# Will this change to a Trainium2 kernel pass its check?

The kernel runs 3 model parts in a row (persimmon, moonl, qwen317) on the 8 cores of one Trainium2 chip. It is written with Tile and Bass and kept as a source tree under src/, which a build step joins into one file. The check builds it, runs it in the instruction-level simulator with the race detector on, and compares the outputs with a reference. The source before the change passes.

## The change

~~~diff
--- a/src/common/exchange.py
+++ b/src/common/exchange.py
@@ -41,6 +41,12 @@
                 masks = [get_cc_xor_peer_info(first + r, r).peer_dma_mask for r in range(1, CORES)]
                 count = sum(engines(m, i).bit_count() for m in masks for i in range(len(pages)))
                 self.call.wait_inc(sem, count, acquire=[page[:] for page, _ in pages])
+    def to_all(self, pages):
+        for page, rows in pages:
+            self.stack_rows(page[:], rows)
+    def store_whole(self, out, pages, tiles):
+        for t, (page, _) in zip(tiles, pages):
+            self.job.sp.dma_start(out[128 * t : 128 * t + 128, :], page[:])
     def store(self, out, pages, tiles):
         for t, (page, rows) in zip(tiles, pages):
             self.job.sp.dma_start(out[128 * t : 128 * t + 16, :], rows)
--- a/src/common/products.py
+++ b/src/common/products.py
@@ -11,15 +11,15 @@
         for k in range(blocks):
             last = pe.matmul(bank.f32[:tokens, :], rows(k), weights(k, cut), start=k == 0, stop=k == blocks - 1)
         full = job.P.tick(last)
+        if ahead:
+            hold(job.dve, full)
+            early = ahead(n, bank.f32)
+            hold(job.act, early)
         if n % 2:
             hold(job.dve, full)
-            if ahead:
-                job.dve.tensor_copy(*ahead(n, bank.f32))
             bank.free = job.V.tick(job.dve.tensor_copy(out[:, cut], bank.f32[:tokens, :]))
         else:
             hold(job.act, full)
-            if ahead:
-                job.act.activation(*ahead(n, bank.f32), Act.Copy)
             bank.free = job.A.tick(job.act.activation(out[:, cut], bank.f32[:tokens, :], Act.Copy))
         marks.append(bank.free)
     return marks, full
--- a/src/ending.py
+++ b/src/ending.py
@@ -29,18 +29,11 @@
             copy()
     x.gather(m.group1[:], own[:])
     with job.section():
-        gate_up.blocks(0, range(0, 2))
-        middle.split_tokens(job, normed)
-        gate_up.blocks(0, range(2, 3))
+        gate_up.blocks(0, range(0, 3))
         summed = middle.sum_rows(job, 2, m.ring(4, 5, 6, 7))
-    x.stack_rows(m.splits[:].rearrange("p j n -> p (j n)"), m.split_rows[16:32].rearrange("p j n -> p (j n)"))
-    with job.section():
         gated = gate_up.blocks(0, range(3, HIDDEN_BLOCKS))
         job.result([m.group0], [gated])
-        arrived = gate_up.blocks(1, range(1))
-        qwen317_plan.load_output(job, [arrived])
-        qwen317_plan.load_values(job, [arrived])
-        gate_up.blocks(1, range(1, 2))
+        gate_up.blocks(1, range(2))
         normed = middle.norm_rows(job, middle.root(job, summed))
         gated = gate_up.blocks(1, range(2, HIDDEN_BLOCKS))
         job.result([m.group1], [gated])
@@ -51,17 +44,26 @@
     x.gather(m.group2[:], own[:])
     down(4, 0, 1)
     with job.section():
-        gate_up.blocks(2, range(1))
-        enter.columns(job, m.recv5, m.splits, m.banks[6])
+        arrived = gate_up.blocks(2, range(1))
+        qwen317_plan.load_values(job, [arrived])
+        qwen317_plan.load_output(job, [arrived])
+        enter.columns(job, m.recv5, m.banks[6])
         gate_up.blocks(2, range(1, 2))
         enter.measure(job, m.banks[7])
-        read = project.project(job, m.banks[5])
+        project.project(job, m.banks[5])
+        tail.rows_out(job, 0, m.ring(6, 7))
+        attend.turn(job, flip_bank)
+        tail.rows_out(job, 1, m.ring(6, 7))
+    tiles, pages = tail.pages(job, (0, 1))
+    x.to_first(pages)
+    with job.tc.If(job.rank < 1):
+        x.store(job.outs[1], pages, tiles)
+    with job.section():
         gated = gate_up.blocks(2, range(2, HIDDEN_BLOCKS))
         job.result([m.group2], [gated])
         job.act.preload_act_table_set("natural_log_exp_and_others")
-        scored = attend.scores(job, m.banks[6], flip_bank)
-        finish.clear(job, [read])
-        softened = attend.soften(job, m.banks[6], scored)
+        scored = attend.scores(job, m.banks[5])
+        softened = attend.soften(job, m.banks[5], scored)
         divided = attend.divide(job, softened)
     down(2)
     with job.section():
@@ -69,23 +71,16 @@
     down(3)
     with job.section():
         mixed = attend.values(job, m.banks[7])
-        tail.rows_out(job, 0, banks)
-        finish.product(job, mixed, m.banks[5])
-    x.gather(m.partials3[:], m.y3[:].rearrange("p (k c) -> p k c", k=1))
+        finish.product(job, mixed, banks)
+    x.stack_rows(m.partials3[:], m.y3[:])
     with job.section():
-        tail.rows_out(job, 1, banks)
-    early = tail.pages(job, (0, 1))
-    x.to_first(early[1])
+        tail.rows_out(job, 2, m.ring(4, 5, 6))
+    tiles, pages = tail.pages(job, (2,))
+    x.to_all(pages)
     with job.section():
-        tail.rows_out(job, 2, banks)
-    late = tail.pages(job, (2,))
-    x.to_first(late[1])
-    with job.section():
-        copies = enter.pick(job, m.recv5, m.splits, banks)
-        finish.tokens(job, copies, m.banks[6])
-        finish.total(job, m.partials3, m.banks[6])
+        copies = enter.pick(job, m.recv5, banks)
+        finish.total(job, m.partials3, copies, m.ring(4, 5, 6, 7))
     with job.tc.If(job.rank < 1):
-        for tiles, pages in (early, late):
-            x.store(job.outs[1], pages, tiles)
+        x.store_whole(job.outs[1], pages, tiles)
         finish.store(job)
 
--- a/src/moonl/attention.py
+++ b/src/moonl/attention.py
@@ -28,10 +28,10 @@
         return self.mem.wo2[:, block, cut]
 def silence_copy(job):
     m = job.mem
-    job.touch(m.wo2, m.odd_flag)
+    job.touch(m.wo2, m.core_flags)
     hold(job.pool, job.wo2_mark, job.flag_mark)
     rows = m.wo2[:, 0, :]
-    job.wo2_ready = job.G.tick(job.pool.tensor_scalar(rows, rows, m.odd_flag[:], None, mybir.AluOpType.mult))
+    job.wo2_ready = job.G.tick(job.pool.tensor_scalar(rows, rows, m.core_flags[:, 0:1], None, mybir.AluOpType.mult))
 def begin(job, marks):
     return Attention(job, View(job, marks))
 
--- a/src/moonl/middle.py
+++ b/src/moonl/middle.py
@@ -43,15 +43,4 @@
     marks, job.normed2_read = flip_rows(job, block, rows, BLOCKS, banks, out, gain, None, normed, keep)
     job.result([out], marks)
     return out
-def split_tokens(job, summed):
-    m, act, dve = job.mem, job.act, job.dve
-    job.touch(m.res21)
-    hold(act, *summed)
-    src = m.res21[:].rearrange("r (p k) -> r k p", k=16)
-    runs = [m.split_rows[:, j, :].rearrange("r (k p) -> r k p", k=16) for j in range(2)]
-    high = job.A.tick(act.activation(runs[0], src, Act.Copy))
-    hold(dve, high)
-    low = job.V.tick(dve.tensor_tensor(runs[1], src, runs[0], Op.subtract))
-    job.tail_marks[1] = [*job.tail_marks[1], low]
-    job.result([m.split_rows], [low])
 
--- a/src/moonl/mlp.py
+++ b/src/moonl/mlp.py
@@ -37,13 +37,17 @@
     m = job.mem
     job.touch(m.hid2T, m.wdn2)
     if tokens is not None:
-        job.touch(tokens)
+        job.touch(tokens, m.res21, m.core_flags)
+        hold(job.dve, job.flag_mark)
     rows = lambda k: m.hid2T[:, k, HIDDEN_PLACES[tile], :]
     weights = lambda k, cut: m.wdn2[:, k, cut]
     last = slice(96, 128)
     def ahead(n, chunk):
         runs = tokens[last, :].rearrange("r (k p) -> r p k", k=16)[:, 32 * n : 32 * n + 32]
-        return runs, chunk[last, :].rearrange("r (p k) -> r p k", k=16)
+        columns = lambda ap: ap.rearrange("r (p k) -> r p k", k=16)
+        owned = columns(m.res21[:, 512 * n : 512 * n + 512])
+        add = job.dve.scalar_tensor_tensor(runs, owned, m.core_flags[:32, 1:2], columns(chunk[last, :]), Op.mult, Op.add)
+        return job.V.tick(add)
     chunks, wait = range(WIDTH // 512), (wait, *job.wdn2_marks)
     return partial_sums(job, banks, rows, HIDDEN_BLOCKS, weights, chunks, out, wait, ahead=None if tokens is None else ahead)
 
--- a/src/moonl/plan.py
+++ b/src/moonl/plan.py
@@ -2,6 +2,7 @@
 import numpy as np
 from src.common import attend
 from src.common.arena import BF16, F32
+from src.qwen317.config import SOURCE
 EIGHT, FOUR = ("core_a", "core_b", "hbm"), ("core_a", "core_b")
 SHARDS = {
     "moonl_w_q": (None, FOUR),
@@ -49,7 +50,7 @@
     put("room3", (128, 8), F32, 210816, (5, 11))
     put("own_angles", (48, 2, 2, 32), BF16, 210848, (1, 7))
     put("angles2", (128, 2, 5, 32), BF16, 211104, (1, 7))
-    put("odd_flag", (128, 1), F32, 211744, (0, 8))
+    put("core_flags", (128, 2), F32, 211744, (0, 10))
     put("qrz", (128, 2, 5, 128), BF16, 122880, (7, 8))
     put("wide_angles", (128, 2, 5, 128), BF16, 176896, (5, 7))
     put("latp", (128, 3, 5, 128), BF16, 173056, (7, 7))
@@ -58,8 +59,6 @@
     put("qraw", (128, 384), BF16, 138496, (7, 7))
     for name, rows, at in (("00", 32, 77824), ("11", 32, 80896), ("21", 16, 83968), ("20", 48, 87040)):
         put(f"yrows{name}", (rows, 1536), BF16, at, (11, 11))
-    put("split_rows", (32, 2, 1536), BF16, 98304, (9, 9))
-    put("splits", (128, 2, 1536), BF16, 173056, (9, 11))
     put("token_rows", (128, 1536), BF16, 43008, (9, 10))
     for t in range(5):
         put(f"leaf{t}", (128, 1536), BF16, {0: 24576, 1: 27648, 4: 30720, 2: 139264, 3: 142336}[t], (10, 11) if t in (0, 1, 4) else (11, 11))
@@ -68,7 +67,7 @@
         put(f"silu{i}", (128, 384), F32, 162816 + 8192 * i, (9, 10))
 def load_projections(job, after):
     m, ins, load = job.mem, job.ins, job.stream.load
-    job.touch(m.wq2, m.wkv, m.wlift, m.angles2, m.own_angles, m.odd_flag)
+    job.touch(m.wq2, m.wkv, m.wlift, m.angles2, m.own_angles, m.core_flags)
     odd = job.rank % 2
     by_block = lambda name: ins[f"moonl_{name}"].rearrange("(k p) c -> p k c", p=128)
     job.wkv_mark = load(m.wkv[:], by_block("w_kv"), after)
@@ -86,8 +85,9 @@
             half, at = t // 3, 16 * (t % 3)
             own = src[bass.ds(job.rank * 16 + 128 * t, 16), :]
             job.angle2_marks.append(load(m.own_angles[at : at + 16, half, j, :], own))
-    flags = job.nc.inline_tensor(np.repeat(np.array([[1.0], [0.0]], np.float32), 128, axis=1), name="odd_flags")
-    job.flag_mark = load(m.odd_flag[:], flags[bass.ds(odd, 1), :].rearrange("o p -> p o"))
+    values = [[1.0 - core % 2, 1.0 if core == SOURCE else 0.0] for core in range(8)]
+    flags = job.nc.inline_tensor(np.repeat(np.array(values, np.float32)[:, None], 128, axis=1), name="core_flags")
+    job.flag_mark = load(m.core_flags[:], flags[bass.ds(job.rank, 1)].rearrange("o p f -> p (o f)"))
 def load_attention(job, after):
     m, odd = job.mem, job.rank % 2
     job.touch(m.wo2)
--- a/src/qwen317/attend.py
+++ b/src/qwen317/attend.py
@@ -8,18 +8,21 @@
     flat = dst.rearrange("p b c -> p (b c)")
     places = bass.AP(tensor=flat.tensor, offset=flat.offset, ap=[flat.ap[0], [34, SEQUENCES], [1, GROUP]])
     return job.dve.tensor_copy(places, src.rearrange("p (b g) -> p b g", g=GROUP))
-def scores(job, bank, flip_bank):
+def turn(job, flip_bank):
     m, pe, dve = job.mem, job.pe, job.dve
-    job.touch(m.qkr3, m.spread_q, m.kcache, m.junk3, m.stats3, m.table16, bank.pair, flip_bank.pair)
+    job.touch(m.qkr3, m.spread_q, m.junk3, m.stats3, m.table16, flip_bank.pair)
     hold(pe, job.qk3_ready, flip_bank.free)
     flipped = job.P.tick(pe.transpose(flip_bank.b16[:, :ROWS], m.qkr3[:, 0, :], job.ident[:ROWS, :ROWS]))
     hold(dve, flipped, job.cleared)
-    flip_bank.free = job.V.tick(spread(job, m.spread_q[:], flip_bank.b16[:, :ROWS]))
+    flip_bank.free = job.spread3_ready = job.V.tick(spread(job, m.spread_q[:], flip_bank.b16[:, :ROWS]))
     hold(dve, job.qk3_ready)
     product = job.V.tick(dve.tensor_tensor(m.junk3[:], m.qkr3[:, 0, :], m.qkr3[:, 1, :], Op.mult))
     hold(dve, product)
     job.new_score = job.V.tick(dve.tensor_reduce(m.stats3[:, 6:7], m.junk3[:], AX.X, Op.add))
-    hold(pe, flip_bank.free, bank.free, *job.key_marks)
+def scores(job, bank):
+    m, pe = job.mem, job.pe
+    job.touch(m.spread_q, m.kcache, bank.pair)
+    hold(pe, job.spread3_ready, bank.free, *job.key_marks)
     for b in range(SEQUENCES):
         last = pe.matmul(bank.f32[:ROWS, :], m.spread_q[:, b, :], m.kcache[:, b, :], start=b == 0, stop=b == SEQUENCES - 1)
     return job.P.tick(last)
@@ -58,7 +61,7 @@
     flip_bank.free = job.pT3_ready = V.tick(dve.tensor_copy(m.pT3[:], flip_bank.b16[:, : ROWS * PAST_BLOCKS]))
 def values(job, bank):
     m, pe = job.mem, job.pe
-    job.touch(m.pT3, m.new3, m.vcache, m.v3, m.spread_o, bank.pair)
+    job.touch(m.pT3, m.new3, m.vcache, m.v3, bank.pair)
     hold(pe, job.pT3_ready, job.new3_ready, bank.free, *job.vcache_marks)
     out = bank.f32[:HEAD, :ROWS]
     pe.matmul(out, m.v3[:], m.new3[:], start=True, stop=False)
@@ -67,7 +70,7 @@
             at = ROWS * j + GROUP * b
             ends = b == SEQUENCES - 1 and j == PAST_BLOCKS - 1
             last = pe.matmul(out[:, GROUP * b : GROUP * b + GROUP], m.vcache[:, b, j, :], m.pT3[:, at : at + GROUP], start=False, stop=ends)
-    hold(job.dve, job.P.tick(last), job.output_cleared)
-    bank.free = job.V.tick(finish.spread(job, out))
+    hold(job.dve, job.P.tick(last))
+    bank.free = finish.heads(job, out)
     return bank.free
 
--- a/src/qwen317/enter.py
+++ b/src/qwen317/enter.py
@@ -2,41 +2,34 @@
 from src.common.norms import inverse_root
 from src.common.order import hold
 from src.common.tables import adder
-from src.qwen317.config import BLOCKS, EPS, GROUP, ROWS, SEQUENCES, SOURCE, WIDTH
+from src.qwen317.config import BLOCKS, EPS, GROUP, ROWS, SEQUENCES, WIDTH
 Op, Act = mybir.AluOpType, mybir.ActivationFunctionType
 RUN = 1536 // BLOCKS
-PIECES = ((slice(0, RUN), RUN), (slice(RUN, 128), 128 - RUN))
 def selections(job):
     m = job.mem
     job.touch(m.twice3, m.ones3, m.table16)
-    chosen = job.ident[:, SEQUENCES * SOURCE : SEQUENCES * SOURCE + SEQUENCES], adder(job, 0, SEQUENCES)
-    for j, columns in enumerate(chosen):
-        twice = m.twice3[:, j, :].rearrange("p (b g) -> p b g", g=GROUP)
-        job.pool.tensor_copy(twice, columns.unsqueeze(2).broadcast_to([128, SEQUENCES, GROUP]))
+    twice = m.twice3[:].rearrange("p (b g) -> p b g", g=GROUP)
+    job.pool.tensor_copy(twice, adder(job, 0, SEQUENCES).unsqueeze(2).broadcast_to([128, SEQUENCES, GROUP]))
     job.pool.memset(m.ones3[:], 1.0)
-def add(job, sources, bank, first=False, last=False):
-    m, pe = job.mem, job.pe
-    for k in range(BLOCKS):
-        for part, n in PIECES:
-            out, cut = bank.f32[part, ROWS * k : ROWS * k + ROWS], slice(RUN * k, RUN * k + n)
-            for j, (rows, which) in enumerate(sources):
-                start, stop = first and k == j == 0, last and k == BLOCKS - 1 and j == len(sources) - 1
-                end = pe.matmul(out, rows[:, cut], m.twice3[:, which, :], start=start, stop=stop)
-    return job.P.tick(end)
-def columns(job, stacked, splits, bank):
+def columns(job, stacked, bank):
     m, pe, act, dve, V = job.mem, job.pe, job.act, job.dve, job.V
     job.touch(m.x3T, m.h3T, m.squares3, m.twice3, m.width_gain3, bank.pair)
     hold(pe, job.turn3_ready, bank.free)
-    add(job, [(splits[:, j], 0) for j in range(2)], bank, first=True)
-    read = add(job, [(stacked, 1)], bank, last=True)
-    job.result([stacked, splits], [read])
+    for k in range(BLOCKS):
+        out, cut = bank.f32[:RUN, ROWS * k : ROWS * k + ROWS], slice(RUN * k, RUN * k + RUN)
+        last = pe.matmul(out, stacked[:, cut], m.twice3[:], start=k == 0, stop=k == BLOCKS - 1)
+    read = job.P.tick(last)
+    job.result([stacked], [read])
+    flat = m.x3T[:].rearrange("p k i -> p (k i)")
+    hold(act, read)
+    copied = job.A.tick(act.activation(flat[:RUN, :], bank.f32[:RUN, :], Act.Copy))
     hold(dve, read, *job.small3_marks)
-    flat = m.x3T[:].rearrange("p k i -> p (k i)")
-    bank.free = V.tick(dve.tensor_copy(flat, bank.f32))
-    hold(dve, bank.free)
+    again = V.tick(dve.tensor_copy(flat[RUN:, :], bank.f32[: 128 - RUN, :]))
+    hold(dve, copied, again)
+    bank.free = copied
     gain = m.width_gain3[:].unsqueeze(2).broadcast_to([128, BLOCKS, ROWS])
     job.h3_ready = V.tick(dve.tensor_tensor(m.h3T[:], m.x3T[:], gain, Op.mult))
-    hold(act, bank.free)
+    hold(act, again)
     job.squares3_ready = job.A.tick(act.activation(m.squares3[:], m.x3T[:], Act.Square))
 def measure(job, bank):
     m, pe, dve, V = job.mem, job.pe, job.dve, job.V
@@ -49,7 +42,7 @@
     bank.free = scaled = inverse_root(job, s(1), bank.f32[:ROWS, 0:1], 1.0 / WIDTH, EPS, job.P.tick(last))
     hold(dve, scaled, *job.small3_marks)
     job.pick3_ready = V.tick(dve.tensor_scalar(m.stats3[:, 13:15], m.pick[:, 0:2], s(1), None, Op.mult))
-def pick(job, stacked, splits, banks):
+def pick(job, stacked, banks):
     m, pe, copies = job.mem, job.pe, []
     job.touch(m.x3, m.twice3)
     order = m.x3[:].rearrange("b (p k) -> b k p", k=BLOCKS)
@@ -58,9 +51,7 @@
         job.touch(bank.pair)
         hold(pe, bank.free)
         out = bank.f32[:ROWS, : 4 * RUN]
-        for j in range(2):
-            pe.matmul(out, m.twice3[:, 0, :], splits[:, j, cut], start=j == 0, stop=False)
-        read = job.P.tick(pe.matmul(out, m.twice3[:, 1, :], stacked[:, cut], start=False, stop=True))
+        read = job.P.tick(pe.matmul(out, m.twice3[:], stacked[:, cut], start=True, stop=True))
         dst, src = order[:, 4 * i : 4 * i + 4], out.rearrange("b (k p) -> b k p", p=RUN)
         if i % 2:
             hold(job.act, read)
@@ -69,6 +60,6 @@
             hold(job.dve, read)
             bank.free = job.V.tick(job.dve.tensor_copy(dst, src))
         copies.append(bank.free)
-    job.result([stacked, splits], [read])
+    job.result([stacked], [read])
     return copies
 
--- a/src/qwen317/finish.py
+++ b/src/qwen317/finish.py
@@ -1,48 +1,39 @@
-import concourse.bass as bass
 from concourse import mybir
 from src.common.order import hold
-from src.qwen317.config import GROUP, SEQUENCES
-Op, Act = mybir.AluOpType, mybir.ActivationFunctionType
-PARTS, PART = 8, 256
-def clear(job, after):
-    m, pool = job.mem, job.pool
-    job.touch(m.spread_o)
-    hold(pool, *after)
-    job.output_cleared = job.G.tick(pool.memset(m.spread_o[:], 0.0))
-def spread(job, src):
-    flat = job.mem.spread_o[:].rearrange("p g n c -> p (g n c)")
-    steps = [[128 * PARTS, GROUP], [128 + SEQUENCES, PARTS], [1, SEQUENCES]]
-    places = bass.AP(tensor=flat.tensor, offset=flat.offset, ap=[flat.ap[0], *steps])
-    heads = src.rearrange("p (b g) -> p g b", g=GROUP).unsqueeze(2).broadcast_to([128, GROUP, PARTS, SEQUENCES])
-    return job.dve.tensor_copy(places, heads)
-def product(job, mixed, bank):
-    m, pe = job.mem, job.pe
-    job.touch(m.spread_o, m.wo3, m.y3, bank.pair)
-    hold(pe, mixed, job.wo3_mark, bank.free)
-    out, ends = bank.f32[:, :PART], GROUP * PARTS - 1
-    for g in range(GROUP):
-        for n in range(PARTS):
-            at = g * PARTS + n
-            last = pe.matmul(out, m.spread_o[:, g, n, :], m.wo3[:, g, PART * n : PART * n + PART], start=at == 0, stop=at == ends)
-    hold(job.dve, job.P.tick(last))
-    bank.free = job.V.tick(job.dve.tensor_copy(m.y3[:], out))
-    job.result([m.y3], [bank.free])
-def tokens(job, copies, bank):
-    m, pe = job.mem, job.pe
-    job.touch(m.x3, m.place3, bank.pair)
-    hold(pe, bank.free, job.turn3_ready, *copies)
-    for n in range(PARTS):
-        at = PART * n % 1536
-        pe.matmul(bank.f32[:, :PART], m.place3[:, 112 - 16 * n : 240 - 16 * n], m.x3[:, at : at + PART], start=n == 0, stop=False)
-def total(job, received, bank):
-    m, pe, dve = job.mem, job.pe, job.dve
-    job.touch(m.table16, m.y2, bank.pair)
-    for r in range(8):
-        last = pe.matmul(bank.f32[:, :PART], job.ident, received[:, r, 0, :], start=False, stop=r == 7)
-    read = job.P.tick(last)
-    hold(dve, read)
-    bank.free = job.V.tick(dve.tensor_copy(m.y2[:], bank.f32[:, :PART]))
-    job.result([m.y2, received], [bank.free, read])
+from src.common.products import partial_sums
+from src.common.tables import adder
+from src.qwen317.config import GROUP, SEQUENCES, WIDTH
+Act = mybir.ActivationFunctionType
+CHUNKS = range(WIDTH // 512)
+def heads(job, src):
+    job.touch(job.mem.heads3)
+    return job.V.tick(job.dve.tensor_copy(job.mem.heads3[:], src.rearrange("p (b g) -> p g b", g=GROUP)))
+def product(job, mixed, banks):
+    m = job.mem
+    job.touch(m.heads3, m.wo3, m.y3)
+    rows, weights = (lambda g: m.heads3[:, g, :]), (lambda g, cut: m.wo3[:, g, cut])
+    marks, _ = partial_sums(job, banks, rows, GROUP, weights, CHUNKS, m.y3, (mixed, job.wo3_mark), SEQUENCES)
+    job.result([m.y3], marks)
+def total(job, received, copies, banks):
+    m, pe, used = job.mem, job.pe, [banks.next() for _ in CHUNKS]
+    job.touch(m.x3, m.halves3, m.table16, m.y2, *(b.pair for b in used))
+    hold(pe, job.turn3_ready, *copies)
+    for n, bank in zip(CHUNKS, used):
+        hold(pe, bank.free)
+        at = 512 * n % 1536
+        pe.matmul(bank.f32[:SEQUENCES, :], m.halves3[:], m.x3[:, at : at + 512], start=True, stop=False)
+    marks = []
+    for n, bank in zip(CHUNKS, used):
+        cut, out = slice(512 * n, 512 * n + 512), bank.f32[:SEQUENCES, :]
+        read = job.P.tick(pe.matmul(out, adder(job, 0, SEQUENCES), received[:, cut], start=False, stop=True))
+        if n % 2:
+            hold(job.act, read)
+            bank.free = job.A.tick(job.act.activation(m.y2[:, cut], out, Act.Copy))
+        else:
+            hold(job.dve, read)
+            bank.free = job.V.tick(job.dve.tensor_copy(m.y2[:, cut], out))
+        marks.append(bank.free)
+    job.result([m.y2, received], [*marks, read])
 def store(job):
-    job.sp.dma_start(job.outs[2].rearrange("s (n c) -> n s c", n=PARTS), job.mem.y2[:])
+    job.sp.dma_start(job.outs[2][:, :], job.mem.y2[:])
 
--- a/src/qwen317/plan.py
+++ b/src/qwen317/plan.py
@@ -13,14 +13,14 @@
     put("wq3", (128, 16, 256), BF16, 106496, (9, 10))
     put("wkv3", (128, 2, 16, 128), BF16, 114688, (9, 10))
     put("vcache", (128, 16, 4, 128), BF16, 122880, (9, 11))
-    put("spread_o", (128, 2, 8, 128), BF16, 106496, (11, 11))
-    put("partials3", (128, 8, 1, 256), BF16, 98304, (11, 11))
+    put("heads3", (128, 2, 16), BF16, 106272, (10, 11))
+    put("partials3", (128, 2048), BF16, 98304, (11, 11))
     put("gain3", (32, 2, 128), BF16, 206432, (8, 11))
     put("angles3", (32, 2, 64), BF16, 206944, (8, 11))
     put("turn3", (32, 2, 2, 128), F32, 207200, (8, 11))
-    put("pick", (32, 242), F32, 209248, (8, 11))
+    put("pick", (32, 18), F32, 209248, (8, 11))
     put("width_gain3", (128, 16), BF16, 210240, (8, 11))
-    put("place3", (32, 240), BF16, 172544, (9, 11))
+    put("halves3", (32, 16), BF16, 172544, (9, 11))
     for i, name in enumerate(("x3T", "h3T", "squares3", "spread_q")):
         put(name, (128, 16, 32), BF16, 196608 + 1024 * i, (10, 11))
     for i, name in enumerate(("qk3", "turned3", "crossed3")):
@@ -33,10 +33,10 @@
     put("new3", (32, 32), BF16, 105984, (10, 11))
     put("stats3", (32, 16), F32, 106048, (10, 11))
     put("ones3", (128, 2), BF16, 106112, (9, 11))
-    put("twice3", (128, 2, 32), BF16, 106144, (9, 11))
+    put("twice3", (128, 32), BF16, 106144, (9, 11))
     put("x3", (32, 1536), BF16, 73728, (11, 11))
-    put("y3", (128, 256), BF16, 76800, (11, 11))
-    put("y2", (128, 256), BF16, 77312, (11, 11))
+    put("y3", (16, 2048), BF16, 90112, (11, 11))
+    put("y2", (16, 2048), BF16, 94208, (11, 11))
 def load_keys(job, after):
     m = job.mem
     job.touch(m.kcache)
@@ -67,9 +67,9 @@
         job.small3_marks.append(load(m.gain3[:, j, :], g, after))
     for j, n in enumerate(("cos", "sin")):
         job.small3_marks.append(load(m.angles3[:, j, :], ins[f"qwen317_{n}"].broadcast_to([32, 64]), after))
-    table, rows = np.zeros((32, 242), np.float32), np.arange(32)
+    table, rows = np.zeros((32, 18), np.float32), np.arange(32)
     table[rows, rows % 2] = 1.0
-    table[rows, 2 + 112 + rows // 2] = 0.5
+    table[rows, 2 + rows // 2] = 0.5
     pick = job.nc.inline_tensor(table, name="pick")
     job.small3_marks.append(load(m.pick[:], pick[:, :], after))
 
--- a/src/qwen317/prepare.py
+++ b/src/qwen317/prepare.py
@@ -22,9 +22,9 @@
     return copy
 def tables(job):
     m, pool, G = job.mem, job.pool, job.G
-    job.touch(m.gain3, m.angles3, m.turn3, m.pick, m.place3)
+    job.touch(m.gain3, m.angles3, m.turn3, m.pick, m.halves3)
     hold(pool, *job.small3_marks)
-    pool.tensor_copy(m.place3[:], m.pick[:, 2:])
+    pool.tensor_copy(m.halves3[:], m.pick[:, 2:])
     for j, scale in ((0, SCALE), (1, 1.0)):
         for part, sign in ((0, -scale), (1, scale)):
             to, other = slice(64 * part, 64 * part + 64), slice(64 - 64 * part, 128 - 64 * part)
--- a/src/schedule.py
+++ b/src/schedule.py
@@ -12,7 +12,7 @@
     m = job.mem
     buffers = [m.gathered0, m.gathered1, m.gathered2, m.tokens0, m.tokens1, m.latent0, m.latent1, m.partials3]
     buffers += m.numbered("recv", range(6)) + m.numbered("page", range(6)) + m.numbered("leaf", range(5))
-    buffers += m.numbered("group", range(3)) + [m.splits]
+    buffers += m.numbered("group", range(3))
     def begun(mark):
         persimmon_plan.load_down_rest(job, [mark])
         moonl_plan.load_projections(job, [mark])
~~~

## Review

The diff moves qwen317 output work, replaces the splits tile by an add of flag-scaled res21 to the down product, written to the tokens argument of mlp.down, and replaces odd_flag by the wider core_flags. First question: in what order does src/ending.py run its sections before the change, and which tiles does each section name?

~~~text
$ cat -n src/ending.py | sed -n '1,80p'
1	from src.common.warm import keep
2	from src.moonl import middle, mlp, tail
3	from src.moonl.config import HIDDEN_BLOCKS, WIDTH
4	from src.qwen317 import attend, enter, finish, prepare, project
5	from src.qwen317 import plan as qwen317_plan
6	def fillers(job):
7	    job.key_marks = [None] * 8
8	    return [lambda bank, pair=pair: prepare.flip_keys(job, pair, bank) for pair in range(8)]
9	def run(job, attended, left):
10	    m, x = job.mem, job.exchange
11	    banks, sum_banks, flip_bank = m.ring(0, 1, 2, 3), m.ring(6, 7), m.banks[4]
12	    gate_up = mlp.GateUp(job)
13	    def down(*tiles):
14	        for t in tiles:
15	            out = job.send_rows()
16	            with job.section():
17	                copies, _ = mlp.down(job, t, out, banks, gate_up.ready, m.token_rows if t == 4 else None)
18	                job.result([out, m.token_rows] if t == 4 else [out], copies)
19	            if t == 4:
20	                x.stack_rows(m.recv5[:, :WIDTH], m.token_rows[112:128, :])
21	            x.scatter(getattr(m, f"recv{t}")[:, :WIDTH], out[:, :WIDTH])
22	    with job.section():
23	        normed = middle.norm_rows(job, middle.sum_rows(job, 1, sum_banks))
24	        copies = [fill(m.banks[i % 4]) for i, fill in enumerate(left)]
25	        keep(job, m.banks[7], 4)
26	        qwen317_plan.load_weights(job, [job.P.last()])
27	        own = middle.flip(job, 1, normed, m.banks[4:6])
28	        for copy in copies:
29	            copy()
30	    x.gather(m.group1[:], own[:])
31	    with job.section():
32	        gate_up.blocks(0, range(0, 2))
33	        middle.split_tokens(job, normed)
34	        gate_up.blocks(0, range(2, 3))
35	        summed = middle.sum_rows(job, 2, m.ring(4, 5, 6, 7))
36	    x.stack_rows(m.splits[:].rearrange("p j n -> p (j n)"), m.split_rows[16:32].rearrange("p j n -> p (j n)"))
37	    with job.section():
38	        gated = gate_up.blocks(0, range(3, HIDDEN_BLOCKS))
39	        job.result([m.group0], [gated])
40	        arrived = gate_up.blocks(1, range(1))
41	        qwen317_plan.load_output(job, [arrived])
42	        qwen317_plan.load_values(job, [arrived])
43	        gate_up.blocks(1, range(1, 2))
44	        normed = middle.norm_rows(job, middle.root(job, summed))
45	        gated = gate_up.blocks(1, range(2, HIDDEN_BLOCKS))
46	        job.result([m.group1], [gated])
47	        own = middle.flip(job, 2, normed, m.banks[4:6])
48	        enter.selections(job)
49	        prepare.tables(job)
50	        prepare.clear(job, [job.V.last()])
51	    x.gather(m.group2[:], own[:])
52	    down(4, 0, 1)
53	    with job.section():
54	        gate_up.blocks(2, range(1))
55	        enter.columns(job, m.recv5, m.splits, m.banks[6])
56	        gate_up.blocks(2, range(1, 2))
57	        enter.measure(job, m.banks[7])
58	        read = project.project(job, m.banks[5])
59	        gated = gate_up.blocks(2, range(2, HIDDEN_BLOCKS))
60	        job.result([m.group2], [gated])
61	        job.act.preload_act_table_set("natural_log_exp_and_others")
62	        scored = attend.scores(job, m.banks[6], flip_bank)
63	        finish.clear(job, [read])
64	        softened = attend.soften(job, m.banks[6], scored)
65	        divided = attend.divide(job, softened)
66	    down(2)
67	    with job.section():
68	        attend.flip_weights(job, flip_bank, divided)
69	    down(3)
70	    with job.section():
71	        mixed = attend.values(job, m.banks[7])
72	        tail.rows_out(job, 0, banks)
73	        finish.product(job, mixed, m.banks[5])
74	    x.gather(m.partials3[:], m.y3[:].rearrange("p (k c) -> p k c", k=1))
75	    with job.section():
76	        tail.rows_out(job, 1, banks)
77	    early = tail.pages(job, (0, 1))
78	    x.to_first(early[1])
79	    with job.section():
80	        tail.rows_out(job, 2, banks)
~~~

The lines showed the order: the old kernel stacked the splits tile at line 36 and gathered partials3 at line 74, while the change stacks y3 and sends pages after section ends. Next: which tiles share bytes and phases in src/moonl/plan.py, where the splits tile and token_rows are placed?

~~~text
$ cat -n src/moonl/plan.py | sed -n '1,80p'
1	import concourse.bass as bass
2	import numpy as np
3	from src.common import attend
4	from src.common.arena import BF16, F32
5	EIGHT, FOUR = ("core_a", "core_b", "hbm"), ("core_a", "core_b")
6	SHARDS = {
7	    "moonl_w_q": (None, FOUR),
8	    "moonl_w_lift": (None, FOUR),
9	    "moonl_w_o": (FOUR, None),
10	    "moonl_w_gate": (None, EIGHT),
11	    "moonl_w_up": (None, EIGHT),
12	    "moonl_w_down": (EIGHT, None),
13	}
14	VECTORS = [f"moonl_{n}" for n in ("g_a", "g_c", "g_m")]
15	def place(mem):
16	    put = mem.place
17	    put("tokens0", (128, 8, 12, 48), BF16, 24576, (5, 7))
18	    put("tokens1", (128, 8, 12, 32), BF16, 33792, (5, 7))
19	    put("group0", (128, 8, 12, 32), BF16, 24576, (8, 9))
20	    put("group1", (128, 8, 12, 16), BF16, 30720, (8, 9))
21	    put("group2", (128, 8, 12, 32), BF16, 33792, (8, 9))
22	    put("latent0", (128, 8, 4, 48), BF16, 39936, (5, 7))
23	    put("latent1", (128, 8, 4, 32), BF16, 43008, (5, 7))
24	    put("v2", (128, 5, 256), BF16, 45056, (7, 8))
25	    put("krT", (128, 5, 128), BF16, 47616, (7, 8))
26	    put("wq2", (128, 12, 384), BF16, 49152, (4, 7))
27	    put("wkv", (128, 12, 448), BF16, 58368, (4, 7))
28	    put("wlift", (128, 3, 512), BF16, 69120, (4, 7))
29	    put("wgu", (128, 12, 1024), BF16, 73728, (5, 10))
30	    put("wo2", (128, 2, 1536), BF16, 98304, (5, 8))
31	    put("wdn2", (128, 4, 1536), BF16, 139264, (8, 10))
32	    put("qnT", (128, 2, 5, 128), BF16, 151552, (7, 8))
33	    put("knT", (128, 2, 5, 128), BF16, 154112, (7, 8))
34	    put("hid2T", (128, 4, 5, 128), BF16, 151552, (9, 10))
35	    put("res20", (48, 1536), F32, 156672, (8, 11))
36	    put("res21", (32, 1536), F32, 164864, (8, 11))
37	    attend.place(mem, "m_", 173056, (8, 8))
38	    put("own0", (128, 12, 48), BF16, 193536, (5, 7))
39	    put("ownlat0", (128, 4, 48), BF16, 194688, (5, 7))
40	    put("own1", (128, 12, 32), BF16, 195072, (5, 7))
41	    put("ownlat1", (128, 4, 32), BF16, 195840, (5, 7))
42	    put("owngroup0", (128, 12, 32), BF16, 193536, (8, 10))
43	    put("owngroup1", (128, 12, 16), BF16, 194304, (8, 10))
44	    put("owngroup2", (128, 12, 32), BF16, 194688, (8, 10))
45	    put("entry_normed", (48, 1536), BF16, 156672, (6, 7))
46	    put("middle_normed", (48, 1536), BF16, 39936, (8, 9))
47	    put("lat32", (48, 128), F32, 104448, (5, 7))
48	    put("latn", (48, 512), BF16, 104960, (5, 7))
49	    put("room3", (128, 8), F32, 210816, (5, 11))
50	    put("own_angles", (48, 2, 2, 32), BF16, 210848, (1, 7))
51	    put("angles2", (128, 2, 5, 32), BF16, 211104, (1, 7))
52	    put("odd_flag", (128, 1), F32, 211744, (0, 8))
53	    put("qrz", (128, 2, 5, 128), BF16, 122880, (7, 8))
54	    put("wide_angles", (128, 2, 5, 128), BF16, 176896, (5, 7))
55	    put("latp", (128, 3, 5, 128), BF16, 173056, (7, 7))
56	    put("qt", (128, 384), F32, 135424, (7, 7))
57	    put("qx", (128, 384), F32, 136960, (7, 7))
58	    put("qraw", (128, 384), BF16, 138496, (7, 7))
59	    for name, rows, at in (("00", 32, 77824), ("11", 32, 80896), ("21", 16, 83968), ("20", 48, 87040)):
60	        put(f"yrows{name}", (rows, 1536), BF16, at, (11, 11))
61	    put("split_rows", (32, 2, 1536), BF16, 98304, (9, 9))
62	    put("splits", (128, 2, 1536), BF16, 173056, (9, 11))
63	    put("token_rows", (128, 1536), BF16, 43008, (9, 10))
64	    for t in range(5):
65	        put(f"leaf{t}", (128, 1536), BF16, {0: 24576, 1: 27648, 4: 30720, 2: 139264, 3: 142336}[t], (10, 11) if t in (0, 1, 4) else (11, 11))
66	    for i in range(2):
67	        put(f"turn2_{i}", (128, 5, 128), F32, 125440 + 2560 * i, (7, 7))
68	        put(f"silu{i}", (128, 384), F32, 162816 + 8192 * i, (9, 10))
69	def load_projections(job, after):
70	    m, ins, load = job.mem, job.ins, job.stream.load
71	    job.touch(m.wq2, m.wkv, m.wlift, m.angles2, m.own_angles, m.odd_flag)
72	    odd = job.rank % 2
73	    by_block = lambda name: ins[f"moonl_{name}"].rearrange("(k p) c -> p k c", p=128)
74	    job.wkv_mark = load(m.wkv[:], by_block("w_kv"), after)
75	    job.wq2_marks = []
76	    for h in range(2):
77	        for first, width, at in ((0, 128, 128 * h), (128, 64, 256 + 64 * h)):
78	            src = by_block("w_q")[:, :, bass.ds(odd * 192 + (192 * h + first), width)]
79	            job.wq2_marks.append(load(m.wq2[:, :, at : at + width], src, after))
80	    job.wlift_mark = load(m.wlift[:], by_block("w_lift")[:, :, bass.ds(odd * 256, 512)], after)
~~~

Lines 29, 59 and 60 above place wgu at 73728 in steps 5 to 10 and the yrows tiles from 77824 on in step 11, and the change calls rows_out before later gate_up blocks. Which memory does tail.py name?

~~~text
$ cat -n src/moonl/tail.py | sed -n '1,80p'
1	from src.common.fold import fold
2	from src.moonl.config import GROUPS, WIDTH
3	from src.moonl.middle import PIECES
4	def rows_out(job, group, banks, which=slice(None), later=None):
5	    m = job.mem
6	    for half, tiles, part in PIECES[group][which]:
7	        out, res = getattr(m, f"yrows{group}{half}"), getattr(m, f"res2{half}")
8	        received = [getattr(m, f"recv{3 * half + j}") for j in tiles]
9	        places = [(j, r[:, :WIDTH]) for j, r in zip(tiles, received)]
10	        job.touch(res)
11	        marks, read = fold(job, places, part.stop, range(WIDTH // 512), banks, res, out, None, part.start, None, later)
12	        done = lambda out=out, received=received, marks=marks, read=read: job.result([out, *received], [*marks, read])
13	        done() if later is None else later.append(done)
14	def pages(job, groups):
15	    m, tiles = job.mem, [(g, t) for g in groups for t in GROUPS[g]]
16	    rows = [getattr(m, f"yrows{g}{t // 3}")[16 * (t % 3) : 16 * (t % 3) + 16, :] for g, t in tiles]
17	    return [t for _, t in tiles], [(getattr(m, f"leaf{t}"), r) for (_, t), r in zip(tiles, rows)]
~~~

Further question: which tiles does src/moonl/mlp.py read in gate_up blocks and in down, and on which marks do those products wait?

~~~text
$ cat -n src/moonl/mlp.py | sed -n '1,80p'
1	from concourse import mybir
2	from src.common.order import Ring, Slot, hold
3	from src.common.products import partial_sums
4	from src.moonl.config import BLOCKS, GROUPS, HIDDEN_BLOCKS, HIDDEN_PLACES, WIDTH
5	Op, Act = mybir.AluOpType, mybir.ActivationFunctionType
6	class GateUp:
7	    def __init__(self, job):
8	        m = job.mem
9	        self.job, self.banks = job, m.ring(0, 1, 2, 3)
10	        self.silus = Ring([Slot(m.silu0), Slot(m.silu1)])
11	    def blocks(self, group, which):
12	        job, m, pe, act, dve = self.job, self.job.mem, self.job.pe, self.job.act, self.job.dve
13	        tokens, tiles = getattr(m, f"group{group}"), GROUPS[group]
14	        width, first = 128 * len(tiles), HIDDEN_PLACES[tiles[0]]
15	        job.touch(m.wgu, m.hid2T, tokens)
16	        hold(pe, *job.wgu_marks)
17	        for h in which:
18	            slot, fulls, banks = self.silus.next(), [], [self.banks.next() for _ in range(2)]
19	            for j, bank in enumerate(banks):
20	                job.touch(bank.pair, slot.t)
21	                hold(pe, bank.free)
22	                for k in range(BLOCKS):
23	                    w = m.wgu[:, k, 512 * j + 128 * h : 512 * j + 128 * h + 128]
24	                    last = pe.matmul(bank.f32[:, :width], w, tokens[:, :, k, :], start=k == 0, stop=k == BLOCKS - 1)
25	                fulls.append(job.P.tick(last))
26	            hold(act, fulls[0], slot.free)
27	            banks[0].free = job.A.tick(act.activation(slot.t[:, :width], banks[0].f32[:, :width], Act.Silu))
28	            hold(dve, fulls[1], banks[0].free)
29	            order = dict(r=8, t=len(tiles))
30	            out = m.hid2T[:, h, first : first + len(tiles), :].rearrange("p t (r i) -> p r t i", r=8)
31	            gate = slot.t[:, :width].rearrange("p (r t i) -> p r t i", **order)
32	            up = banks[1].f32[:, :width].rearrange("p (r t i) -> p r t i", **order)
33	            banks[1].free = slot.free = job.V.tick(dve.tensor_tensor(out, gate, up, Op.mult))
34	        self.ready = slot.free
35	        return fulls[1]
36	def down(job, tile, out, banks, wait, tokens=None):
37	    m = job.mem
38	    job.touch(m.hid2T, m.wdn2)
39	    if tokens is not None:
40	        job.touch(tokens)
41	    rows = lambda k: m.hid2T[:, k, HIDDEN_PLACES[tile], :]
42	    weights = lambda k, cut: m.wdn2[:, k, cut]
43	    last = slice(96, 128)
44	    def ahead(n, chunk):
45	        runs = tokens[last, :].rearrange("r (k p) -> r p k", k=16)[:, 32 * n : 32 * n + 32]
46	        return runs, chunk[last, :].rearrange("r (p k) -> r p k", k=16)
47	    chunks, wait = range(WIDTH // 512), (wait, *job.wdn2_marks)
48	    return partial_sums(job, banks, rows, HIDDEN_BLOCKS, weights, chunks, out, wait, ahead=None if tokens is None else ahead)
~~~

Gate_up.blocks reads wgu columns 512*j+128*h of every k at line 23, and yrows00 starts 4096 bytes into wgu. That overlap is a hazard. Further question: which values have GROUPS, PIECES, HIDDEN_BLOCKS, HIDDEN_PLACES, SOURCE and SEQUENCES, some of which decide the bytes and tiles touched by rows_out and gate_up?

~~~text
$ grep -rnE '(GROUPS|PIECES|HIDDEN_BLOCKS|HIDDEN_PLACES|SOURCE|SEQUENCES|WIDTH|ROWS|GROUP|BLOCKS|EPS)\b.* = ' src
src/qwen317/config.py:1:SEQUENCES, GROUP, WIDTH, BLOCKS = 16, 2, 2048, 16
src/qwen317/config.py:2:ROWS, HEAD, PAST, PAST_BLOCKS = 32, 128, 512, 4
src/qwen317/config.py:3:EPS = 1e-6
src/qwen317/config.py:5:SOURCE = 7
src/qwen317/enter.py:8:PIECES = ((slice(0, RUN), RUN), (slice(RUN, 128), 128 - RUN))
src/moonl/config.py:1:TOKENS, TILES, WIDTH, BLOCKS = 640, 5, 1536, 12
src/moonl/config.py:3:LATENT, LATENT_BLOCKS = 384, 3
src/moonl/config.py:4:HIDDEN_BLOCKS = 4
src/moonl/config.py:7:GROUPS = ((0, 1), (4,), (3, 2))
src/moonl/config.py:8:HIDDEN_PLACES = {0: 0, 1: 1, 3: 2, 2: 3, 4: 4}
src/moonl/config.py:9:EPS = 1e-6
src/moonl/middle.py:10:PIECES = (((0, (0, 1), slice(0, 32)),), ((1, (1,), slice(0, 32)),), ((1, (0,), slice(0, 16)), (0, (2,), slice(32, 48))))
src/common/norms.py:4:EPS = {1e-5: 0, 1e-6: 1}
src/persimmon/config.py:1:TOKENS, TILES, WIDTH, BLOCKS = 768, 6, 2048, 16
src/persimmon/config.py:4:HIDDEN, HIDDEN_BLOCKS = 1024, 8
src/persimmon/config.py:6:GROUPS = ((0, 1), (2,), (3, 4, 5))
src/persimmon/config.py:7:EPS = 1e-5
src/persimmon/norm_in.py:7:ROWS = 48
src/persimmon/middle.py:10:PIECES = ((0, (0, 1), slice(0, 32)), (0, (2,), slice(32, 48)), (1, (0, 1, 2), slice(0, 48)))
~~~

The printed lines place yrows00 at 77824 inside wgu (73728 plus 12*1024*2 bytes), and rows_out writes it while gate_up reads wgu afterwards. Further question: which pages of docs speak of races, overlapping tensors, critical sections and stale reads, so that the outcome of the wgu and yrows overlap can be told?

~~~text
$ grep -rnE 'overlap|race|critical|unwritten|uninit|stale' docs
(library or docs, not printed)
~~~

Further question: which lines of the Tile page on critical sections tell when a section starts and how a tensor placed over another is handled?

~~~text
$ grep -rnE 'done=|tile_critical|same bytes|alloc_sbuf_tensor|share.*bytes' docs/trainium-docs/programming-models/02-tile.md
(library or docs, not printed)
~~~

The page grep pointed to lines 118 to 163 of the Tile page on sections, aliases and done lists, and line 154, on sections with done=, counts two tensors as aliases when alloc_sbuf_tensor_at put them on shared bytes under different names. How does the page order aliases inside one body and across sections?

~~~text
$ cat -n docs/trainium-docs/programming-models/02-tile.md | sed -n '118,166p'
(library or docs, not printed)
~~~

For sections with done=, line 154 has accesses to such aliases ordered at a body's edges as if they overlapped in one tensor. A second hazard stands in the changed columns: ACT and DVE both read bank 6 from partition 0. Do docs lines state that concurrent reads of one PSUM bank by ACT and DVE, with nothing ordering them, are an error?

~~~text
$ grep -rnE 'PSUM_COLLISION|PsumBankConflict|same PSUM bank|one PSUM bank|same bank' docs
(library or docs, not printed)
~~~

Further question: in src/qwen317/enter.py before the change, which engines read the columns bank, and on which marks do columns and measure wait?

~~~text
$ cat -n src/qwen317/enter.py | sed -n '1,74p'
1	from concourse import mybir
2	from src.common.norms import inverse_root
3	from src.common.order import hold
4	from src.common.tables import adder
5	from src.qwen317.config import BLOCKS, EPS, GROUP, ROWS, SEQUENCES, SOURCE, WIDTH
6	Op, Act = mybir.AluOpType, mybir.ActivationFunctionType
7	RUN = 1536 // BLOCKS
8	PIECES = ((slice(0, RUN), RUN), (slice(RUN, 128), 128 - RUN))
9	def selections(job):
10	    m = job.mem
11	    job.touch(m.twice3, m.ones3, m.table16)
12	    chosen = job.ident[:, SEQUENCES * SOURCE : SEQUENCES * SOURCE + SEQUENCES], adder(job, 0, SEQUENCES)
13	    for j, columns in enumerate(chosen):
14	        twice = m.twice3[:, j, :].rearrange("p (b g) -> p b g", g=GROUP)
15	        job.pool.tensor_copy(twice, columns.unsqueeze(2).broadcast_to([128, SEQUENCES, GROUP]))
16	    job.pool.memset(m.ones3[:], 1.0)
17	def add(job, sources, bank, first=False, last=False):
18	    m, pe = job.mem, job.pe
19	    for k in range(BLOCKS):
20	        for part, n in PIECES:
21	            out, cut = bank.f32[part, ROWS * k : ROWS * k + ROWS], slice(RUN * k, RUN * k + n)
22	            for j, (rows, which) in enumerate(sources):
23	                start, stop = first and k == j == 0, last and k == BLOCKS - 1 and j == len(sources) - 1
24	                end = pe.matmul(out, rows[:, cut], m.twice3[:, which, :], start=start, stop=stop)
25	    return job.P.tick(end)
26	def columns(job, stacked, splits, bank):
27	    m, pe, act, dve, V = job.mem, job.pe, job.act, job.dve, job.V
28	    job.touch(m.x3T, m.h3T, m.squares3, m.twice3, m.width_gain3, bank.pair)
29	    hold(pe, job.turn3_ready, bank.free)
30	    add(job, [(splits[:, j], 0) for j in range(2)], bank, first=True)
31	    read = add(job, [(stacked, 1)], bank, last=True)
32	    job.result([stacked, splits], [read])
33	    hold(dve, read, *job.small3_marks)
34	    flat = m.x3T[:].rearrange("p k i -> p (k i)")
35	    bank.free = V.tick(dve.tensor_copy(flat, bank.f32))
36	    hold(dve, bank.free)
37	    gain = m.width_gain3[:].unsqueeze(2).broadcast_to([128, BLOCKS, ROWS])
38	    job.h3_ready = V.tick(dve.tensor_tensor(m.h3T[:], m.x3T[:], gain, Op.mult))
39	    hold(act, bank.free)
40	    job.squares3_ready = job.A.tick(act.activation(m.squares3[:], m.x3T[:], Act.Square))
41	def measure(job, bank):
42	    m, pe, dve, V = job.mem, job.pe, job.dve, job.V
43	    s = lambda i: m.stats3[:, i : i + 1]
44	    job.touch(m.squares3, m.ones3, m.stats3, m.pick, bank.pair)
45	    hold(pe, job.squares3_ready, job.turn3_ready, bank.free)
46	    out = bank.f32[:ROWS, 0:2]
47	    for k in range(BLOCKS):
48	        last = pe.matmul(out, m.squares3[:, k, :], m.ones3[:], start=k == 0, stop=k == BLOCKS - 1)
49	    bank.free = scaled = inverse_root(job, s(1), bank.f32[:ROWS, 0:1], 1.0 / WIDTH, EPS, job.P.tick(last))
50	    hold(dve, scaled, *job.small3_marks)
51	    job.pick3_ready = V.tick(dve.tensor_scalar(m.stats3[:, 13:15], m.pick[:, 0:2], s(1), None, Op.mult))
52	def pick(job, stacked, splits, banks):
53	    m, pe, copies = job.mem, job.pe, []
54	    job.touch(m.x3, m.twice3)
55	    order = m.x3[:].rearrange("b (p k) -> b k p", k=BLOCKS)
56	    for i in range(4):
57	        bank, cut = banks.next(), slice(4 * RUN * i, 4 * RUN * i + 4 * RUN)
58	        job.touch(bank.pair)
59	        hold(pe, bank.free)
60	        out = bank.f32[:ROWS, : 4 * RUN]
61	        for j in range(2):
62	            pe.matmul(out, m.twice3[:, 0, :], splits[:, j, cut], start=j == 0, stop=False)
63	        read = job.P.tick(pe.matmul(out, m.twice3[:, 1, :], stacked[:, cut], start=False, stop=True))
64	        dst, src = order[:, 4 * i : 4 * i + 4], out.rearrange("b (k p) -> b k p", p=RUN)
65	        if i % 2:
66	            hold(job.act, read)
67	            bank.free = job.A.tick(job.act.activation(dst, src, Act.Copy))
68	        else:
69	            hold(job.dve, read)
70	            bank.free = job.V.tick(job.dve.tensor_copy(dst, src))
71	        copies.append(bank.free)
72	    job.result([stacked, splits], [read])
73	    return copies
~~~

Further question: which placements in src/ lie at byte addresses from 211000 to 212999, since core_flags grows to eight bytes at 211744 and stays until step 10?

~~~text
$ grep -rnE '\b21[12][0-9]{3}\b' src
src/moonl/plan.py:51:    put("angles2", (128, 2, 5, 32), BF16, 211104, (1, 7))
src/moonl/plan.py:52:    put("odd_flag", (128, 1), F32, 211744, (0, 8))
src/common/arena.py:6:BYTES = 212736
src/persimmon/plan.py:69:    put("vec_cols", (128, 128), F32, 212032, (0, 11))
src/persimmon/plan.py:71:    put("ones", (33, 128), BF16, 211776, (0, 7))
~~~

The docs grep pointed to 02-psum.md lines 187 to 206, which say that unordered accesses of two engines to one bank and quadrant raise PsumBankConflict in the simulator's race detector; core_flags ends at 211744+8, below 211776, so those bytes are free. Do lines 185 to 210 also cover a pair of two reads?

~~~text
$ cat -n docs/trainium-docs/memories/02-psum.md | sed -n '183,210p'
(library or docs, not printed)
~~~

The PSUM page, lines 187 to 206, counts two unordered reads by ACT and DVE in one bank and quadrant as a conflict. Left open is how the simulator names a wgu read after the yrows write. Which class does the check report?

## Verdict

1. The change splits the columns copy: ACT reads bank 6 partitions 0 to 95 (RUN = 1536/16 = 96) and DVE reads partitions 0 to 31 of the same bank.
2. Before, enter.py line 35 was one DVE copy, and ACT waited for it at line 39.
3. Now each copy waits for the PE mark; DVE adds small3_marks. The DVE wait on copied comes after its read, and the ACT wait on again comes after its read, so nothing printed orders the two. Between the instructions inside one tc.tile_critical() body, Tile inserts no waits of its own (02-tile.md line 118). The PSUM page, lines 187 to 206, counts unordered ACT and DVE reads in one quadrant of one bank as a conflict that the race detector reports.
4. A second fault follows: rows_out writes yrows00 at 77824 and yrows11 at 80896, inside wgu (73728 to 98304), before gate_up.blocks(2, range(2, 4)) reads every k at mlp.py line 23. Tile's alias rule likely orders that pair across sections, so the later products would read overwritten weights.
5. Closed: core_flags ends at 211752, before ones at 211776; partial_sums makes ACT wait for the DVE read. Open: leaf page handshakes and the rounding of token_rows to BF16.
6. Step 3 comes first in the program and weighs most: likely PsumBankConflict, a data race.

Forecast: data race.

## The check

~~~text
tile_stack_persimmon_moonl_qwen317.py: 43 modules, 2322 lines
E   concourse.bass_interp.WorkerRaceCondition: Worker process crashed during simulation: 1 (exit code 1), 2 (exit code 1), 3 (exit code 1), 5 (exit code 1), 6 (exit code 1), 7 (exit code 1), 8 (exit code 1)
E   Worker 1 raised bass_rust.PsumBankConflict: PSUM bank conflict (core 0): DVE READ(pair3) and the earlier Activation READ(pair3) both use PSUM bank 6, partitions 0-31, and nothing orders them: the earlier instruction is Activation instruction #309 and engine DVE is only synchronized with Activation instructions through #308. Two engines may not access one 2048-byte PSUM bank within the same 32-partition quadrant at the same time, reads included and whether or not their bytes overlap (here partitions 0-95 on Activation and 0-31 on DVE): the bank is one single-ported RAM per partition and the hardware does not arbitrate. On trn2 the NEFF runs to completion and NRT reports TRAINIUM_NC_ERROR_TYPE_PSUM_COLLISION (NRT_EXEC_COMPLETED_WITH_ERR, code 1004), a colliding read can return corrupted data and a colliding Activation or DVE write is mostly dropped; measured for every pairing of a PE write, an Activation read or write and a DVE read or write in one block, clean across quadrants and across banks. Order the two with a semaphore wait, or put them on different banks. (neuron-cc's sched
E   Prior Instruction I-5198 : ACT Activation wait:S[pe_count]>=340 out=[dt.bfloat16@timed_kernel/x3T_254_set:[[512, 96], [1, 512]]] in=[dt.float32@pair3_set:[[1024, 96], [1, 512]], 0, 1, 0] func=ActivationFunctionType.Copy  update:S[act_count]++1 layer=timed_kernel
E   Current Instruction I-5206 : DVE TensorCopy wait:S[load6]>=80 out=[dt.bfloat16@timed_kernel/x3T_254_set+49152:[[512, 32], [1, 512]]] in=[dt.float32@pair3_set:[[1024, 32], [1, 512]]]  update:S[dve_count]++1 layer=timed_kernel
E   Prior READ AP: PhysicalAccessPattern(ap=[[1024, 96], [1, 512]], offset=0, dtype=dt.float32, dynamic_ap_info=None, memref='pair3', memsetref='pair3_set', shape_register=None, bass_ap=None)
E   Current READ AP: PhysicalAccessPattern(ap=[[1024, 32], [1, 512]], offset=0, dtype=dt.float32, dynamic_ap_info=None, memref='pair3', memsetref='pair3_set', shape_register=None, bass_ap=None)
E   Prior Instruction Traceback:
E     File "test_sim_stack_persimmon_moonl_qwen317.py", line 1161, in test_tile_stack_persimmon_moonl_qwen317
E       _rtest()
E     File "test_sim_stack_persimmon_moonl_qwen317.py", line 867, in test_tile_stack_persimmon_moonl_qwen317
E       _ret = tile_stack_persimmon_moonl_qwen317_kernel(tc, ins, outs)
E     File "src/main.py:9, in tile_stack_persimmon_moonl_qwen317_kernel
E       schedule__run(common_job__Job(tc, ins, outs))
E     File "src/schedule.py:29, in schedule__run
E       ending__run(job, units.read, fillers)
E     File "src/ending.py:50, in ending__run
E       qwen317_enter__columns(job, m.recv5, m.banks[6])
E     File "src/qwen317/enter.py:25, in qwen317_enter__columns
E       copied = job.A.tick(act.activation(flat[:qwen317_enter__RUN, :], bank.f32[:qwen317_enter__RUN, :], qwen317_enter__Act.Copy))
E   Current Instruction Traceback:
E     File "test_sim_stack_persimmon_moonl_qwen317.py", line 1161, in test_tile_stack_persimmon_moonl_qwen317
E       _rtest()
E     File "test_sim_stack_persimmon_moonl_qwen317.py", line 867, in test_tile_stack_persimmon_moonl_qwen317
E       _ret = tile_stack_persimmon_moonl_qwen317_kernel(tc, ins, outs)
E     File "src/main.py:9, in tile_stack_persimmon_moonl_qwen317_kernel
E       schedule__run(common_job__Job(tc, ins, outs))
E     File "src/schedule.py:29, in schedule__run
E       ending__run(job, units.read, fillers)
E     File "src/ending.py:50, in ending__run
E       qwen317_enter__columns(job, m.recv5, m.banks[6])
E     File "src/qwen317/enter.py:27, in qwen317_enter__columns
E       again = V.tick(dve.tensor_copy(flat[qwen317_enter__RUN:, :], bank.f32[: 128 - qwen317_enter__RUN, :]))
E   (The other workers' errors are in this exception's `raised`, and on stderr.)
1 failed
~~~

## Finding the cause

The output showed PsumBankConflict on bank 6, partitions 0 to 31, between the ACT copy of line 25 and the DVE copy of line 27. What do the changed lines of enter.py look like, so that a patch can order the two reads?

~~~text
$ cat -n src/qwen317/enter.py | sed -n '10,46p'
10	    job.touch(m.twice3, m.ones3, m.table16)
11	    twice = m.twice3[:].rearrange("p (b g) -> p b g", g=GROUP)
12	    job.pool.tensor_copy(twice, adder(job, 0, SEQUENCES).unsqueeze(2).broadcast_to([128, SEQUENCES, GROUP]))
13	    job.pool.memset(m.ones3[:], 1.0)
14	def columns(job, stacked, bank):
15	    m, pe, act, dve, V = job.mem, job.pe, job.act, job.dve, job.V
16	    job.touch(m.x3T, m.h3T, m.squares3, m.twice3, m.width_gain3, bank.pair)
17	    hold(pe, job.turn3_ready, bank.free)
18	    for k in range(BLOCKS):
19	        out, cut = bank.f32[:RUN, ROWS * k : ROWS * k + ROWS], slice(RUN * k, RUN * k + RUN)
20	        last = pe.matmul(out, stacked[:, cut], m.twice3[:], start=k == 0, stop=k == BLOCKS - 1)
21	    read = job.P.tick(last)
22	    job.result([stacked], [read])
23	    flat = m.x3T[:].rearrange("p k i -> p (k i)")
24	    hold(act, read)
25	    copied = job.A.tick(act.activation(flat[:RUN, :], bank.f32[:RUN, :], Act.Copy))
26	    hold(dve, read, *job.small3_marks)
27	    again = V.tick(dve.tensor_copy(flat[RUN:, :], bank.f32[: 128 - RUN, :]))
28	    hold(dve, copied, again)
29	    bank.free = copied
30	    gain = m.width_gain3[:].unsqueeze(2).broadcast_to([128, BLOCKS, ROWS])
31	    job.h3_ready = V.tick(dve.tensor_tensor(m.h3T[:], m.x3T[:], gain, Op.mult))
32	    hold(act, again)
33	    job.squares3_ready = job.A.tick(act.activation(m.squares3[:], m.x3T[:], Act.Square))
34	def measure(job, bank):
35	    m, pe, dve, V = job.mem, job.pe, job.dve, job.V
36	    s = lambda i: m.stats3[:, i : i + 1]
37	    job.touch(m.squares3, m.ones3, m.stats3, m.pick, bank.pair)
38	    hold(pe, job.squares3_ready, job.turn3_ready, bank.free)
39	    out = bank.f32[:ROWS, 0:2]
40	    for k in range(BLOCKS):
41	        last = pe.matmul(out, m.squares3[:, k, :], m.ones3[:], start=k == 0, stop=k == BLOCKS - 1)
42	    bank.free = scaled = inverse_root(job, s(1), bank.f32[:ROWS, 0:1], 1.0 / WIDTH, EPS, job.P.tick(last))
43	    hold(dve, scaled, *job.small3_marks)
44	    job.pick3_ready = V.tick(dve.tensor_scalar(m.stats3[:, 13:15], m.pick[:, 0:2], s(1), None, Op.mult))
45	def pick(job, stacked, banks):
46	    m, pe, copies = job.mem, job.pe, []
~~~

Further question: which placements in src/ name addresses from 160000 to 189999, since the splits bytes at 173056 may now be free for the yrows tiles written before the last wgu reads?

~~~text
$ grep -rnE '\b1[678][0-9]{4}\b' src
src/qwen317/plan.py:23:    put("halves3", (32, 16), BF16, 172544, (9, 11))
src/moonl/plan.py:37:    put("res21", (32, 1536), F32, 164864, (8, 11))
src/moonl/plan.py:38:    attend.place(mem, "m_", 173056, (8, 8))
src/moonl/plan.py:55:    put("wide_angles", (128, 2, 5, 128), BF16, 176896, (5, 7))
src/moonl/plan.py:56:    put("latp", (128, 3, 5, 128), BF16, 173056, (7, 7))
src/moonl/plan.py:67:        put(f"silu{i}", (128, 384), F32, 162816 + 8192 * i, (9, 10))
src/persimmon/plan.py:33:        put(f"turned{i}", (128, 8, 64), F32, 160768 + 2048 * i, (0, 0))
src/persimmon/plan.py:34:        put(f"squares{i}", (128, 8, 64), F32, 164864 + 2048 * i, (0, 0))
src/persimmon/plan.py:35:        put(f"crossed{i}", (128, 8, 32), F32, 168960 + 1024 * i, (0, 0))
src/persimmon/plan.py:36:        put(f"qkr{i}", (128, 512), BF16, 171008 + 1024 * i, (0, 0))
src/persimmon/plan.py:37:        put(f"qk_sums{i}", (128, 16), F32, 180288 + 64 * i, (0, 1))
src/persimmon/plan.py:40:    put("angles", (128, 2, 6, 16), BF16, 177792, (0, 0))
src/persimmon/plan.py:41:    put("head_gain", (128, 2, 64), F32, 183744, (0, 0))
src/persimmon/plan.py:42:    put("small_rows", (1, 896), BF16, 184256, (0, 0))
src/persimmon/plan.py:43:    put("norm_cols16", (128, 2, 16), BF16, 179968, (0, 0))
src/persimmon/plan.py:44:    put("norm_cols", (128, 2, 16), F32, 180032, (0, 0))
src/persimmon/plan.py:46:    put("room_b", (128, 32), F32, 180416, (0, 0))
src/persimmon/plan.py:47:    put("first_room", (128, 11, 48), F32, 186304, (0, 0))
src/persimmon/plan.py:48:    put("normed1", (48, 2048), BF16, 173056, (0, 0))
src/persimmon/plan.py:49:    put("table32", (128, 608), F32, 181248, (0, 0))
src/persimmon/plan.py:50:    put("vec_rows", (128, 128), BF16, 186048, (0, 0))
src/persimmon/plan.py:54:    put("res1", (48, 2048), F32, 164864, (1, 7))
src/persimmon/plan.py:57:    attend.place(mem, "p_", 173056, (1, 2))
src/persimmon/plan.py:59:        put(f"send{i}", (128, 2048), BF16, 181248 + 4096 * i, (1, 10))
~~~

Further question: on which load semaphores does src/common/stream.py set its marks, since the added DVE wait on flag_mark falls long after its load?

~~~text
$ cat -n src/common/stream.py | sed -n '1,30p'
1	from src.common.order import Mark, hold
2	class Stream:
3	    def __init__(self, job, depth):
4	        self.job, self.depth, self.count = job, depth, 0
5	        self.sems = [job.tc.alloc_semaphore(f"load{i}") for i in range(depth)]
6	    def load(self, dst, src, after=()):
7	        sp, lap, sem = self.job.sp, self.count // self.depth, self.sems[self.count % self.depth]
8	        if lap:
9	            sp.wait_ge(sem, 16 * lap)
10	        hold(sp, *after)
11	        sp.dma_start(dst, src).then_inc(sem, 16)
12	        self.count += 1
13	        return Mark(sem, 16 * lap + 16)
14	class Batch:
15	    def __init__(self, job, engine, name):
16	        self.engine, self.sem, self.count = engine, job.tc.alloc_semaphore(name), 0
17	    def load(self, dst, src):
18	        self.engine.dma_start(dst, src).then_inc(self.sem, 16)
19	        self.count += 1
20	    def landed(self):
21	        return Mark(self.sem, 16 * self.count)
~~~

Further question: what do the place calls of src/common add around 173056, since moonl plan line 37 (38 after the change) starts the m_ tiles there?

~~~text
$ grep -rnE 'place\(|put\(|at \+' src/common
src/common/flip.py:16:            last = pe.transpose(bank.b16[:, rows * at : rows * at + rows], block(k), job.ident[:rows, :rows])
src/common/arena.py:19:    def place(self, name, shape, dtype, at, phases):
src/common/arena.py:23:        assert at % 32 == 0 and at + size <= BYTES, (name, at, size)
src/common/arena.py:25:            apart = at >= hi or lo >= at + size or phases[0] > last or first > phases[1]
src/common/arena.py:27:        self.placed.append((name, at, at + size, *phases))
src/common/tables.py:48:        batch.load(m.vec_rows[at : at + n, :], src.rearrange("(n p) -> n p", p=P))
src/common/tables.py:49:        first[name], at = at, at + n
src/common/tables.py:60:    return job.mem.vec_cols[:, at : at + 1]
src/common/tables.py:63:    return job.mem.vec_cols[:, at : at + n]
src/common/exchange.py:9:    return able[at] | able[at + 1]
src/common/attend.py:6:def place(mem, prefix, at, phases):
src/common/attend.py:8:        mem.place(f"{prefix}probs{i}", (128, 768), BF16, at + 1536 * i, phases)
src/common/attend.py:9:        mem.place(f"{prefix}probsT{i}", (128, 768), BF16, at + 3072 + 1536 * i, phases)
src/common/attend.py:10:        mem.place(f"{prefix}mixT{i}", (128, 256), BF16, at + 6144 + 512 * i, phases)
src/common/attend.py:11:    mem.place(f"{prefix}soft_room", (128, 8), F32, at + 7168, phases)
src/common/attend.py:44:            done = [self.output(self.out_banks)] if len(self.chunks) > 1 and self.view.chunks_a_step > 1 else []
src/common/attend.py:52:                done.append(self.output(self.out_banks))
src/common/attend.py:54:                done.append(self.output(self.third_banks if i > 3 else self.out_banks))
src/common/attend.py:59:            yield self.output(self.late_banks)
src/common/attend.py:107:        rows, cols = view.mix_place(u.head)
src/common/attend.py:118:    def output(self, banks):
src/common/norms.py:8:        job.eps_ready = job.V.tick(job.dve.memset(job.mem.eps[:, at : at + 1], eps))
~~~

Further question: does the changed src/ending.py indeed run both early rows_out products before gate_up.blocks(2, range(2, HIDDEN_BLOCKS))?

~~~text
$ cat -n src/ending.py | sed -n '44,86p'
44	    x.gather(m.group2[:], own[:])
45	    down(4, 0, 1)
46	    with job.section():
47	        arrived = gate_up.blocks(2, range(1))
48	        qwen317_plan.load_values(job, [arrived])
49	        qwen317_plan.load_output(job, [arrived])
50	        enter.columns(job, m.recv5, m.banks[6])
51	        gate_up.blocks(2, range(1, 2))
52	        enter.measure(job, m.banks[7])
53	        project.project(job, m.banks[5])
54	        tail.rows_out(job, 0, m.ring(6, 7))
55	        attend.turn(job, flip_bank)
56	        tail.rows_out(job, 1, m.ring(6, 7))
57	    tiles, pages = tail.pages(job, (0, 1))
58	    x.to_first(pages)
59	    with job.tc.If(job.rank < 1):
60	        x.store(job.outs[1], pages, tiles)
61	    with job.section():
62	        gated = gate_up.blocks(2, range(2, HIDDEN_BLOCKS))
63	        job.result([m.group2], [gated])
64	        job.act.preload_act_table_set("natural_log_exp_and_others")
65	        scored = attend.scores(job, m.banks[5])
66	        softened = attend.soften(job, m.banks[5], scored)
67	        divided = attend.divide(job, softened)
68	    down(2)
69	    with job.section():
70	        attend.flip_weights(job, flip_bank, divided)
71	    down(3)
72	    with job.section():
73	        mixed = attend.values(job, m.banks[7])
74	        finish.product(job, mixed, banks)
75	    x.stack_rows(m.partials3[:], m.y3[:])
76	    with job.section():
77	        tail.rows_out(job, 2, m.ring(4, 5, 6))
78	    tiles, pages = tail.pages(job, (2,))
79	    x.to_all(pages)
80	    with job.section():
81	        copies = enter.pick(job, m.recv5, banks)
82	        finish.total(job, m.partials3, copies, m.ring(4, 5, 6, 7))
83	    with job.tc.If(job.rank < 1):
84	        x.store_whole(job.outs[1], pages, tiles)
85	        finish.store(job)
~~~

Further question: where do the yrows and core_flags lines of the changed moonl plan stand, and do the yrows addresses still lie inside wgu?

~~~text
$ cat -n src/moonl/plan.py | sed -n '28,68p'
28	    put("wkv", (128, 12, 448), BF16, 58368, (4, 7))
29	    put("wlift", (128, 3, 512), BF16, 69120, (4, 7))
30	    put("wgu", (128, 12, 1024), BF16, 73728, (5, 10))
31	    put("wo2", (128, 2, 1536), BF16, 98304, (5, 8))
32	    put("wdn2", (128, 4, 1536), BF16, 139264, (8, 10))
33	    put("qnT", (128, 2, 5, 128), BF16, 151552, (7, 8))
34	    put("knT", (128, 2, 5, 128), BF16, 154112, (7, 8))
35	    put("hid2T", (128, 4, 5, 128), BF16, 151552, (9, 10))
36	    put("res20", (48, 1536), F32, 156672, (8, 11))
37	    put("res21", (32, 1536), F32, 164864, (8, 11))
38	    attend.place(mem, "m_", 173056, (8, 8))
39	    put("own0", (128, 12, 48), BF16, 193536, (5, 7))
40	    put("ownlat0", (128, 4, 48), BF16, 194688, (5, 7))
41	    put("own1", (128, 12, 32), BF16, 195072, (5, 7))
42	    put("ownlat1", (128, 4, 32), BF16, 195840, (5, 7))
43	    put("owngroup0", (128, 12, 32), BF16, 193536, (8, 10))
44	    put("owngroup1", (128, 12, 16), BF16, 194304, (8, 10))
45	    put("owngroup2", (128, 12, 32), BF16, 194688, (8, 10))
46	    put("entry_normed", (48, 1536), BF16, 156672, (6, 7))
47	    put("middle_normed", (48, 1536), BF16, 39936, (8, 9))
48	    put("lat32", (48, 128), F32, 104448, (5, 7))
49	    put("latn", (48, 512), BF16, 104960, (5, 7))
50	    put("room3", (128, 8), F32, 210816, (5, 11))
51	    put("own_angles", (48, 2, 2, 32), BF16, 210848, (1, 7))
52	    put("angles2", (128, 2, 5, 32), BF16, 211104, (1, 7))
53	    put("core_flags", (128, 2), F32, 211744, (0, 10))
54	    put("qrz", (128, 2, 5, 128), BF16, 122880, (7, 8))
55	    put("wide_angles", (128, 2, 5, 128), BF16, 176896, (5, 7))
56	    put("latp", (128, 3, 5, 128), BF16, 173056, (7, 7))
57	    put("qt", (128, 384), F32, 135424, (7, 7))
58	    put("qx", (128, 384), F32, 136960, (7, 7))
59	    put("qraw", (128, 384), BF16, 138496, (7, 7))
60	    for name, rows, at in (("00", 32, 77824), ("11", 32, 80896), ("21", 16, 83968), ("20", 48, 87040)):
61	        put(f"yrows{name}", (rows, 1536), BF16, at, (11, 11))
62	    put("token_rows", (128, 1536), BF16, 43008, (9, 10))
63	    for t in range(5):
64	        put(f"leaf{t}", (128, 1536), BF16, {0: 24576, 1: 27648, 4: 30720, 2: 139264, 3: 142336}[t], (10, 11) if t in (0, 1, 4) else (11, 11))
65	    for i in range(2):
66	        put(f"turn2_{i}", (128, 5, 128), F32, 125440 + 2560 * i, (7, 7))
67	        put(f"silu{i}", (128, 384), F32, 162816 + 8192 * i, (9, 10))
68	def load_projections(job, after):
~~~

Those lines showed that ending.py 54 and 56 run rows_out before the wgu reads of line 62, that yrows00 and yrows11 still lie inside wgu, and that no printed tile of steps 10 or 11 holds 173056 to 179200. The changed columns lines leave both copies unordered. Does the kernel pass with both cured?

PsumBankConflict on bank 6, partitions 0 to 31: the ACT copy of enter.py line 25 and the DVE copy of line 27 read the same bank. Line 24 holds ACT for the PE mark, line 26 holds DVE for the PE mark and small3_marks, and line 28 holds DVE for copied after its read. The change set this off by replacing one DVE copy with an ACT copy and a DVE copy. The patch holds DVE for copied before its read and frees the bank with again, the later read. A second fault of the change, not in the message: rows_out at ending.py lines 54 and 56 writes yrows00 (77824) and yrows11 (80896) inside wgu before line 62 reads wgu. The patch places both in the bytes that splits left, 173056 to 173056 + 2*3072 = 179200, from step 10.

~~~diff
--- a/src/moonl/plan.py
+++ b/src/moonl/plan.py
@@ -57,8 +57,8 @@
     put("qt", (128, 384), F32, 135424, (7, 7))
     put("qx", (128, 384), F32, 136960, (7, 7))
     put("qraw", (128, 384), BF16, 138496, (7, 7))
-    for name, rows, at in (("00", 32, 77824), ("11", 32, 80896), ("21", 16, 83968), ("20", 48, 87040)):
-        put(f"yrows{name}", (rows, 1536), BF16, at, (11, 11))
+    for name, rows, at, first in (("00", 32, 173056, 10), ("11", 32, 176128, 10), ("21", 16, 83968, 11), ("20", 48, 87040, 11)):
+        put(f"yrows{name}", (rows, 1536), BF16, at, (first, 11))
     put("token_rows", (128, 1536), BF16, 43008, (9, 10))
     for t in range(5):
         put(f"leaf{t}", (128, 1536), BF16, {0: 24576, 1: 27648, 4: 30720, 2: 139264, 3: 142336}[t], (10, 11) if t in (0, 1, 4) else (11, 11))
--- a/src/qwen317/enter.py
+++ b/src/qwen317/enter.py
@@ -23,10 +23,10 @@
     flat = m.x3T[:].rearrange("p k i -> p (k i)")
     hold(act, read)
     copied = job.A.tick(act.activation(flat[:RUN, :], bank.f32[:RUN, :], Act.Copy))
-    hold(dve, read, *job.small3_marks)
+    hold(dve, copied, *job.small3_marks)
     again = V.tick(dve.tensor_copy(flat[RUN:, :], bank.f32[: 128 - RUN, :]))
-    hold(dve, copied, again)
-    bank.free = copied
+    hold(dve, again)
+    bank.free = again
     gain = m.width_gain3[:].unsqueeze(2).broadcast_to([128, BLOCKS, ROWS])
     job.h3_ready = V.tick(dve.tensor_tensor(m.h3T[:], m.x3T[:], gain, Op.mult))
     hold(act, again)
~~~

The build likely accepts the placements, PsumBankConflict on bank 6 should go away because DVE waits for the ACT copy, and the later gate_up products likely read intact wgu bytes. The kernel likely passes; the rounding of token_rows to BF16 is the remaining doubt.

~~~text
tile_stack_persimmon_moonl_qwen317.py: 43 modules, 2322 lines
Relative error of output 0 in the simulator: 3.856e-03
Relative error of output 1 in the simulator: 5.331e-03
Relative error of output 2 in the simulator: 5.366e-03
1 passed
~~~

The fix was run again with one part left out at a time (lines of the changed kernel):
- src/moonl/plan.py:60: needed; without it: E   concourse.bass_interp.WorkerFailure: Worker process crashed during simulation: 1 (exit code 1), 2 (exit code 1), 3 (exit code 1), 4 (exit code 1), 5 (exit code 1), 6 (exit code 1), 7 (exit code 1)
- src/qwen317/enter.py:26: needed; without it: E   concourse.bass_interp.WorkerRaceCondition: Worker process crashed during simulation: 1 (exit code 1), 3 (exit code 1), 4 (exit code 1), 5 (exit code 1), 6 (exit code 1)
- src/qwen317/enter.py:28: not needed, the check passes without it.

What is left of the fix, which passes:

~~~diff
--- a/src/moonl/plan.py
+++ b/src/moonl/plan.py
@@ -57,8 +57,8 @@
     put("qt", (128, 384), F32, 135424, (7, 7))
     put("qx", (128, 384), F32, 136960, (7, 7))
     put("qraw", (128, 384), BF16, 138496, (7, 7))
-    for name, rows, at in (("00", 32, 77824), ("11", 32, 80896), ("21", 16, 83968), ("20", 48, 87040)):
-        put(f"yrows{name}", (rows, 1536), BF16, at, (11, 11))
+    for name, rows, at, first in (("00", 32, 173056, 10), ("11", 32, 176128, 10), ("21", 16, 83968, 11), ("20", 48, 87040, 11)):
+        put(f"yrows{name}", (rows, 1536), BF16, at, (first, 11))
     put("token_rows", (128, 1536), BF16, 43008, (9, 10))
     for t in range(5):
         put(f"leaf{t}", (128, 1536), BF16, {0: 24576, 1: 27648, 4: 30720, 2: 139264, 3: 142336}[t], (10, 11) if t in (0, 1, 4) else (11, 11))
--- a/src/qwen317/enter.py
+++ b/src/qwen317/enter.py
@@ -23,7 +23,7 @@
     flat = m.x3T[:].rearrange("p k i -> p (k i)")
     hold(act, read)
     copied = job.A.tick(act.activation(flat[:RUN, :], bank.f32[:RUN, :], Act.Copy))
-    hold(dve, read, *job.small3_marks)
+    hold(dve, copied, *job.small3_marks)
     again = V.tick(dve.tensor_copy(flat[RUN:, :], bank.f32[: 128 - RUN, :]))
     hold(dve, copied, again)
     bank.free = copied
~~~

## Why

In columns of src/qwen317/enter.py the change splits the copy out of bank 6: ACT reads partitions 0 to 95 (line 25) and DVE reads partitions 0 to 31 (line 27), both after one PE mark, with DVE's wait on copied placed after its read. The check reported PsumBankConflict for this pair; with line 26 of the fix left out, a run ended in WorkerRaceCondition again, its printed line naming no bank. The change also placed the rows_out writes of yrows00 and yrows11, inside wgu, before later gate_up.blocks reads of wgu. Without the move of both tiles a run gave WorkerFailure, its printed line naming no tile, so that mechanism is not isolated. The columns copy held with DVE as its one reader, or with DVE waiting for ACT's read, and failed with both reading partitions 0 to 31 unordered.

Read before the verdict: src/ending.py:1-80, src/moonl/plan.py:1-80, src/moonl/tail.py:1-80, src/moonl/mlp.py:1-80, docs/trainium-docs/programming-models/02-tile.md:118-166, src/qwen317/enter.py:1-74, docs/trainium-docs/memories/02-psum.md:183-210.
